# Will this change to a Trainium2 kernel pass its check?

The kernel runs 3 model parts in a row (dcn, ernie, nllbd) on the 8 cores of one Trainium2 chip. It is written with Tile and Bass and kept as a source tree under src/, which a build step joins into one file. The check builds it, runs it in the instruction-level simulator with the race detector on, and compares the outputs with a reference. The source before the change passes.

## The change

~~~diff
--- a/src/ernie/out.py
+++ b/src/ernie/out.py
@@ -1,4 +1,5 @@
 from src.common.matmul import accumulate
+from src.common.order import mark
 from src.common.shapes import BF16, F32, P
 def block(k, ex, b):
     nc, parts, mid, rows = k.nc, k.arena[f"ernie.d_all{b}"], k.arena[f"ernie.mid{b}"], k.arena[f"ernie.y{b}"]
@@ -7,7 +8,8 @@
     yT = k.tmp([P, 8, 2, 16], BF16, "yT")
     for odd in range(2):
         pick = lambda ap: ap.rearrange("p (c t two) -> p c t two", c=8, two=2)[:, :, :, odd]
-        nc.vector.tensor_add(yT[:, :, odd, :], pick(acc[:]), pick(mid[:]))
+        inst = nc.vector.tensor_add(yT[:, :, odd, :], pick(acc[:]), pick(mid[:]))
+    mark(k, f"out{b}", inst)
     yield
     ps = k.arena.bank("tp", [32, 8, P], BF16)
     for c in range(8):
--- a/src/ernie/plan.py
+++ b/src/ernie/plan.py
@@ -2,44 +2,48 @@
 from src.common.shapes import F32, P
 from src.common.stream import Load
 from src.ernie.config import BLOCKS, TOKENS
+START = ("nllbd.memory", "ernie.attn1", "tail1")
+ATTN = ("ernie.attn0", "ernie.attn1", "tail2")
+MIXED = ("ernie.attn0", "tail1", "tail2")
+MID = ("ernie.attn1", "tail2", "tail2")
+FFN = ("ernie.ffn0", "tail2", "tail3")
+OUT = ("ernie.ffn0", "tail3", "tail3")
 COLUMNS = [("ernie_g_a", 8), ("ernie_g_m", 8)]
 ROWS = []
 LOADS = [
-    Load("ernie.w_q", "ernie_w_q", (P, 8, 256), "dcn.cross1", "ernie.ffn0", after="c1"),
-    Load("ernie.w_k", "ernie_w_k", (P, 8, P), "dcn.cross1", "ernie.ffn0", after="c1"),
-    Load("ernie.w_v", "ernie_w_v", (P, 8, P), "dcn.cross1", "ernie.ffn0", after="c1"),
-    Load("ernie.w_o", "ernie_w_o", (P, 2, 1024), "dcn.cross1", "ernie.attn2", after="c1"),
-    Load("ernie.w_gate", "ernie_w_gate", (P, 8, 384), "ernie.attn0", "ernie.ffn2", after="qkv0"),
-    Load("ernie.w_up", "ernie_w_up", (P, 8, 384), "ernie.attn0", "ernie.ffn2", after="qkv0"),
-    Load("ernie.w_down", "ernie_w_down", (P, 3, 1024), "ernie.attn0", "ernie.ffn2", after="qkv0"),
+    Load("ernie.w_q", "ernie_w_q", (P, 8, 256), "dcn.cross1", "tail1", after="c1"),
+    Load("ernie.w_k", "ernie_w_k", (P, 8, P), "dcn.cross1", "tail1", after="c1"),
+    Load("ernie.w_v", "ernie_w_v", (P, 8, P), "dcn.cross1", "tail1", after="c1"),
+    Load("ernie.w_o", "ernie_w_o", (P, 2, 1024), "dcn.cross1", "tail2", after="c1"),
+    Load("ernie.w_gate", "ernie_w_gate", (P, 8, 384), "ernie.attn0", "tail3", after="qkv0"),
+    Load("ernie.w_up", "ernie_w_up", (P, 8, 384), "ernie.attn0", "tail3", after="qkv0"),
+    Load("ernie.w_down", "ernie_w_down", (P, 3, 1024), "ernie.attn0", "tail3", after="qkv0"),
 ]
-LAST = "ernie.out2"
-WOVEN = ("nllbd.memory", "ernie.attn0", "ernie.ffn0")
 BUFFERS = [b for load in LOADS for b in load.buffers()] + [
     Buf("ernie.angles", (P, 2, 6, 64), "start", "dcn.deep2"),
     *(Buf(f"ernie.angles{i}", (P, 6, 64, 2), "dcn.deep2", "dcn.deep2") for i in range(2)),
-    Buf("ernie.cos", (P, TOKENS), "dcn.deep2", "ernie.ffn0"),
-    Buf("ernie.sin", (P, TOKENS), "dcn.deep2", "ernie.ffn0"),
-    Buf("ernie.x", (P, 8, P), "dcn.hand", "ernie.mid2"),
-    Buf("ernie.kT", (P, TOKENS), "ernie.attn0", "ernie.attn2"),
-    Buf("ernie.v", (P, 6, P), "ernie.attn0", "ernie.attn2"),
+    Buf("ernie.cos", (P, TOKENS), "dcn.deep2", "tail1"),
+    Buf("ernie.sin", (P, TOKENS), "dcn.deep2", "tail1"),
+    Buf("ernie.x", (P, 8, P), "dcn.hand", "tail2"),
+    Buf("ernie.kT", (P, TOKENS), "nllbd.memory", "tail2"),
+    Buf("ernie.v", (P, 6, P), "nllbd.memory", "tail2"),
 ]
 for b in range(BLOCKS):
     BUFFERS += [
-        Buf(f"ernie.raw{b}", (P, 4, 256), WOVEN[b], WOVEN[b] if b == 2 else f"ernie.attn{b}"),
-        Buf(f"ernie.q{b}", (P, 2, 256), WOVEN[b], f"ernie.attn{b}"),
-        Buf(f"ernie.mix{b}", (P, 2, 256), f"ernie.attn{b}", f"ernie.attn{b}"),
-        *(Buf(f"ernie.probs{b}{h}", (P, 256 * b + 256), f"ernie.attn{b}", f"ernie.attn{b}") for h in range(2)),
-        *(Buf(f"ernie.probsT{b}{l}", (P, 2 * b + 2, 2, P), f"ernie.attn{b}", f"ernie.attn{b}") for l in range(2)),
-        Buf(f"ernie.in{b}", (P, 256), "dcn.hand", "ernie.ffn0"),
-        Buf(f"ernie.in_all{b}", (P, 8, 256), "dcn.hand", f"ernie.attn{b}"),
-        Buf(f"ernie.o_send{b}", (P, 8, 256), f"ernie.attn{b}", LAST if b else "ernie.ffn0"),
-        Buf(f"ernie.o_all{b}", (P, 8, 256), "dcn.hand", f"ernie.mid{b}"),
-        Buf(f"ernie.mid{b}", (P, 256), f"ernie.mid{b}", f"ernie.out{b}", F32),
-        Buf(f"ernie.h{b}", (P, 256), f"ernie.mid{b}", LAST),
-        Buf(f"ernie.h_all{b}", (P, 8, 256), "dcn.hand", f"ernie.ffn{b}"),
-        Buf(f"ernie.d_send{b}", (P, 8, 256), f"ernie.ffn{b}", LAST),
-        Buf(f"ernie.d_all{b}", (P, 8, 256), "dcn.hand", f"ernie.out{b}"),
-        Buf(f"ernie.y{b}", (32, 1024), f"ernie.out{b}", LAST),
+        Buf(f"ernie.in{b}", (P, 256), "dcn.hand", "tail1"),
+        Buf(f"ernie.in_all{b}", (P, 8, 256), "dcn.hand", START[b]),
+        Buf(f"ernie.raw{b}", (P, 4, 256), START[b], START[b]),
+        Buf(f"ernie.q{b}", (P, 2, 256), START[b], MIXED[b]),
+        *(Buf(f"ernie.probs{b}{h}", (P, 256 * b + 256), ATTN[b], MIXED[b]) for h in range(2)),
+        *(Buf(f"ernie.probsT{b}{l}", (P, 2 * b + 2, 2, P), ATTN[b], MIXED[b]) for l in range(2)),
+        Buf(f"ernie.mix{b}", (P, 2, 256), ATTN[b], MIXED[b]),
+        Buf(f"ernie.o_send{b}", (P, 8, 256), MIXED[b], FFN[b]),
+        Buf(f"ernie.o_all{b}", (P, 8, 256), "dcn.hand", MID[b]),
+        Buf(f"ernie.mid{b}", (P, 256), MID[b], OUT[b], F32),
+        Buf(f"ernie.h{b}", (P, 256), MID[b], "tail1" if b == 0 else "tail3"),
+        Buf(f"ernie.h_all{b}", (P, 8, 256), "dcn.hand", FFN[b]),
+        Buf(f"ernie.d_send{b}", (P, 8, 256), FFN[b], "tail2" if b == 0 else "tail3"),
+        Buf(f"ernie.d_all{b}", (P, 8, 256), "dcn.hand", OUT[b]),
+        Buf(f"ernie.y{b}", (32, 1024), OUT[b], "tail2" if b == 0 else "tail3"),
     ]
 
--- a/src/main.py
+++ b/src/main.py
@@ -19,7 +19,7 @@
 def tile_stack_dcn_ernie_nllbd_kernel(tc, ins, outs):
     last = ORDER[-1][-1]
     bufs = BUFFERS + consts.buffers(last)
-    bufs += Vectors.buffers("early", "start", "dcn.x", last) + Vectors.buffers("late", "ernie.attn1", "ernie.attn1", last)
+    bufs += Vectors.buffers("early", "start", "dcn.x", last) + Vectors.buffers("late", "ernie.attn1", "ernie.ffn0", last)
     with (
         tc.sbuf_pool(name="arena", bufs=1) as sbuf,
         tc.sbuf_pool(name="work", bufs=2) as work,
--- a/src/nllbd/flow.py
+++ b/src/nllbd/flow.py
@@ -1,18 +1,12 @@
 from src.nllbd import attn_out, cross_attn, ffn, out, self_attn
-def layer(k, ex, at):
-    at("nllbd.self")
+def layer(k, ex):
     yield from self_attn.mix(k, ex)
     yield
-    at("nllbd.self_out")
     yield from attn_out.add(k, ex, "o", "nllbd.mix_all", "nllbd.x", "nllbd.x1")
-    at("nllbd.cross")
     yield from cross_attn.mix(k, ex)
     yield
-    at("nllbd.cross_out")
     yield from attn_out.add(k, ex, "co", "nllbd.cmix_all", "nllbd.x1", "nllbd.x2")
-    at("nllbd.ffn")
     yield from ffn.partial(k, ex)
     yield
-    at("nllbd.out")
     yield from out.output(k, ex)
 
--- a/src/nllbd/plan.py
+++ b/src/nllbd/plan.py
@@ -8,38 +8,38 @@
 EARLY_COLUMNS = [("nllbd_b_ck", 1)]
 EARLY_ROWS = [[("nllbd_b_cv", 0)]]
 LOADS = [
-    Load("nllbd.mem", "nllbd_mem", (P, 3, 1024), "ernie.attn0", "ernie.attn0", after="qkv0"),
-    Load("nllbd.w_ck", "nllbd_w_ck", (P, 8, P), "ernie.attn0", "ernie.attn1", after="qkv0"),
-    Load("nllbd.w_cv", "nllbd_w_cv", (P, 8, P), "ernie.attn0", "ernie.attn1", after="qkv0"),
-    Load("nllbd.w_q", "nllbd_w_q", (P, 8, P), "ernie.attn0", "nllbd.self", after="qkv0"),
-    Load("nllbd.w_k", "nllbd_w_k", (P, 8, P), "ernie.attn0", "nllbd.self", after="qkv0"),
-    Load("nllbd.w_v", "nllbd_w_v", (P, 8, P), "ernie.attn0", "nllbd.self", after="qkv0"),
-    Load("nllbd.w_o", "nllbd_w_o", (P, 8, P), "ernie.attn0", "nllbd.self_out", after="qkv0"),
-    Load("nllbd.w_cq", "nllbd_w_cq", (P, 8, P), "ernie.attn0", "nllbd.cross", after="qkv0"),
-    Load("nllbd.w_co", "nllbd_w_co", (P, 8, P), "ernie.attn0", "nllbd.cross_out", after="qkv0"),
-    Load("nllbd.w_up", "nllbd_w_up", (P, 8, 512), "ernie.ffn0", "nllbd.ffn", after="ffn0"),
-    Load("nllbd.w_down", "nllbd_w_down", (P, 4, 1024), "ernie.ffn0", "nllbd.ffn", after="ffn0"),
+    Load("nllbd.mem", "nllbd_mem", (P, 3, 1024), "ernie.attn0", "ernie.ffn0", after="qkv0"),
+    Load("nllbd.w_ck", "nllbd_w_ck", (P, 8, P), "ernie.attn0", "ernie.ffn0", after="qkv0"),
+    Load("nllbd.w_cv", "nllbd_w_cv", (P, 8, P), "ernie.attn0", "ernie.ffn0", after="qkv0"),
+    Load("nllbd.w_q", "nllbd_w_q", (P, 8, P), "ernie.attn0", "tail2", after="qkv0"),
+    Load("nllbd.w_k", "nllbd_w_k", (P, 8, P), "ernie.attn0", "tail2", after="qkv0"),
+    Load("nllbd.w_v", "nllbd_w_v", (P, 8, P), "ernie.attn0", "tail2", after="qkv0"),
+    Load("nllbd.w_o", "nllbd_w_o", (P, 8, P), "ernie.attn0", "tail2", after="qkv0"),
+    Load("nllbd.w_cq", "nllbd_w_cq", (P, 8, P), "ernie.attn0", "tail3", after="qkv0"),
+    Load("nllbd.w_co", "nllbd_w_co", (P, 8, P), "ernie.attn0", "tail3", after="qkv0"),
+    Load("nllbd.w_up", "nllbd_w_up", (P, 8, 512), "ernie.out0", "tail3", after="out0"),
+    Load("nllbd.w_down", "nllbd_w_down", (P, 4, 1024), "ernie.out0", "tail3", after="out0"),
 ]
 BUFFERS = [b for load in LOADS for b in load.buffers()] + [
-    Buf("nllbd.memT", (P, 8, MEMORY), "nllbd.memory", "ernie.attn1"),
-    Buf("nllbd.kcT", (P, MEMORY), "nllbd.memory", "nllbd.cross"),
-    Buf("nllbd.vc", (P, 3, P), "nllbd.memory", "nllbd.cross"),
-    Buf("nllbd.x", (P, 1024), "dcn.hand", "nllbd.self_out"),
-    Buf("nllbd.q", (P, 2, N), "nllbd.memory", "nllbd.cross"),
-    Buf("nllbd.mix", (P, N), "nllbd.self", "nllbd.self_out"),
-    Buf("nllbd.mix_all", (P, 8, N), "dcn.hand", "nllbd.self_out"),
-    Buf("nllbd.o", (N, P), "nllbd.self_out", "nllbd.self_out"),
-    Buf("nllbd.o_all", (N, 8, P), "dcn.hand", "nllbd.self_out"),
-    Buf("nllbd.x1", (N, 1024), "nllbd.self_out", "nllbd.cross_out", F32),
-    Buf("nllbd.cmix", (P, N), "nllbd.cross", "nllbd.cross_out"),
-    Buf("nllbd.cmix_all", (P, 8, N), "dcn.hand", "nllbd.cross_out"),
-    Buf("nllbd.co", (N, P), "nllbd.cross_out", "nllbd.cross_out"),
-    Buf("nllbd.co_all", (N, 8, P), "dcn.hand", "nllbd.cross_out"),
-    Buf("nllbd.x2", (N, 1024), "nllbd.cross_out", "nllbd.out", F32),
-    Buf("nllbd.part", (N, 8, P), "nllbd.ffn", "nllbd.out"),
-    Buf("nllbd.part_all", (N, 8, P), "dcn.hand", "nllbd.out"),
-    Buf("nllbd.sum", (N, P), "nllbd.out", "nllbd.out", F32),
-    Buf("nllbd.sum_all", (N, 8, P), "dcn.hand", "nllbd.out", F32),
-    Buf("nllbd.y", (N, 1024), "nllbd.out", "nllbd.out"),
+    Buf("nllbd.memT", (P, 8, MEMORY), "ernie.attn1", "ernie.ffn0"),
+    Buf("nllbd.kcT", (P, MEMORY), "ernie.attn1", "tail3"),
+    Buf("nllbd.vc", (P, 3, P), "ernie.attn1", "tail3"),
+    Buf("nllbd.x", (P, 1024), "dcn.hand", "tail2"),
+    Buf("nllbd.q", (P, 2, N), "tail1", "tail3"),
+    Buf("nllbd.mix", (P, N), "tail1", "tail3"),
+    Buf("nllbd.mix_all", (P, 8, N), "dcn.hand", "tail2"),
+    Buf("nllbd.o", (N, P), "tail1", "tail3"),
+    Buf("nllbd.o_all", (N, 8, P), "dcn.hand", "tail2"),
+    Buf("nllbd.x1", (N, 1024), "tail1", "tail3", F32),
+    Buf("nllbd.cmix", (P, N), "tail2", "tail3"),
+    Buf("nllbd.cmix_all", (P, 8, N), "dcn.hand", "tail3"),
+    Buf("nllbd.co", (N, P), "tail2", "tail3"),
+    Buf("nllbd.co_all", (N, 8, P), "dcn.hand", "tail3"),
+    Buf("nllbd.x2", (N, 1024), "tail2", "tail3", F32),
+    Buf("nllbd.part", (N, 8, P), "tail3", "tail3"),
+    Buf("nllbd.part_all", (N, 8, P), "dcn.hand", "tail3"),
+    Buf("nllbd.sum", (N, P), "tail3", "tail3", F32),
+    Buf("nllbd.sum_all", (N, 8, P), "dcn.hand", "tail3", F32),
+    Buf("nllbd.y", (N, 1024), "tail3", "tail3"),
 ]
 
--- a/src/schedule.py
+++ b/src/schedule.py
@@ -11,10 +11,8 @@
 from src.nllbd import flow as nllbd
 from src.nllbd import memory
 ORDER = [
-    ("start", "dcn.x"), ("dcn.deep1",), ("dcn.deep2",), ("dcn.cross1",), ("dcn.out",), ("dcn.hand",), ("nllbd.memory",), ("ernie.attn0",),
-    ("ernie.attn1", "ernie.mid0"), ("ernie.ffn0", "ernie.mid1"),
-    ("ernie.attn2", "ernie.out0", "ernie.ffn1", "ernie.mid2", "ernie.out1", "ernie.ffn2", "ernie.out2", "nllbd.self", "nllbd.self_out",
-     "nllbd.cross", "nllbd.cross_out", "nllbd.ffn", "nllbd.out"),
+    ("start", "dcn.x"), ("dcn.deep1",), ("dcn.deep2",), ("dcn.cross1",), ("dcn.out",), ("dcn.hand",), ("nllbd.memory",),
+    ("ernie.attn0",), ("ernie.attn1",), ("ernie.ffn0", "ernie.out0"), ("tail1",), ("tail2",), ("tail3",),
 ]
 def _start(k):
     k.nc.scalar.preload_act_table_set("natural_log_exp_and_others")
@@ -66,23 +64,23 @@
         )
         _second_block(k, ex, w)
         _third_block(k, ex, w)
-        w.add(n=nllbd.layer(k, ex, at))
-        w.play("am am am aq aq A O")
+        w.add(n=nllbd.layer(k, ex))
+        w.play("A O")
         at("ernie.attn1")
         k.late.load(k.nc.sync)
-        w.play("q Q b m b M x b X b B T")
+        w.play("qq m xX Q mm bb f")
+        at("ernie.ffn0")
+        k.late.turn()
+        w.play("ff F M bbb pP")
+        at("ernie.out0")
         hand.gather(k, ex, 0)
-        k.late.turn()
-        w.play("f")
-        at("ernie.ffn0")
-        w.play("ff r fffF rr R y Y")
+        w.play("B T n rr n rr n R n cc n y n Y c n cc n C gg n")
         hand.gather(k, ex, 1)
-        w.play("pP")
+        w.play("u n u n U n gg n gg n zG n Z")
         hand.gather(k, ex, 2)
-        at("ernie.out0")
-        w.play("cc n g n c n n c n c n gg C n uu U g n g n n g n n G n Z n")
+        w.play("v n vv n v n s vv SV n")
         hand.gather(k, ex, 3)
-        w.play("s S n vv n v n v n vv V n h H N")
+        w.play("hH N")
         w.finish()
 def _second_block(k, ex, w):
     w.add(
~~~

## Review

The change rewrites buffer lifetimes in src/ernie/plan.py and src/nllbd/plan.py, the range of the late vectors in src/main.py, the order of phases and the weave string in src/schedule.py. How does src/schedule.py build the weave and where does it call at()?

~~~text
$ cat -n src/schedule.py | sed -n '1,80p'
1	from src.common import consts
2	from src.common.exchange import opened
3	from src.common.fibers import Weave, run
4	from src.common.shapes import BF16
5	from src.dcn import cross, deep, hand
6	from src.dcn import out as dcn_out
7	from src.dcn import x as dcn_x
8	from src.ernie import attention, attn_out, ffn, mid, qkv, rope
9	from src.ernie import out as ernie_out
10	from src.ernie.config import BLOCKS
11	from src.nllbd import flow as nllbd
12	from src.nllbd import memory
13	ORDER = [
14	    ("start", "dcn.x"), ("dcn.deep1",), ("dcn.deep2",), ("dcn.cross1",), ("dcn.out",), ("dcn.hand",), ("nllbd.memory",), ("ernie.attn0",),
15	    ("ernie.attn1", "ernie.mid0"), ("ernie.ffn0", "ernie.mid1"),
16	    ("ernie.attn2", "ernie.out0", "ernie.ffn1", "ernie.mid2", "ernie.out1", "ernie.ffn2", "ernie.out2", "nllbd.self", "nllbd.self_out",
17	     "nllbd.cross", "nllbd.cross_out", "nllbd.ffn", "nllbd.out"),
18	]
19	def _start(k):
20	    k.nc.scalar.preload_act_table_set("natural_log_exp_and_others")
21	    k.stream.advance("start")
22	    dcn_x.load_die(k)
23	    k.vec.load(k.nc.scalar)
24	    rope.load(k)
25	    k.stream.advance("dcn.x")
26	    consts.build(k)
27	    dcn_x.load_own(k)
28	def _dcn(k, at):
29	    received = [k.arena[f"dcn.{n}"][:] for n in ("z_all", "part_all0", "part_all1")]
30	    with opened(k, len(received), received, dies_only=True) as ex:
31	        dcn_x.turn_die(k)
32	        k.vec.turn()
33	        cross.first(k, ex)
34	        at("dcn.deep1")
35	        deep.first(k)
36	        dcn_x.turn_own(k)
37	        deep.second(k, ex)
38	        rope.tables(k)
39	        cross.begin(k)
40	        dcn_out.gain(k)
41	        run(cross.second(k))
42	        at("dcn.cross1")
43	        for half in range(2):
44	            deep.reduce(k, half)
45	        return dcn_out.output(k, cross.third(k))
46	def _received(k):
47	    names = ["nllbd.x"] + [f"nllbd.{n}_all" for n in ("mix", "o", "cmix", "co", "part", "sum")]
48	    names += [f"ernie.{n}_all{b}" for n in ("in", "o", "h", "d") for b in range(BLOCKS)]
49	    return [k.arena[n][:] for n in names] + [t[:, :] for t in (*k.y0_all, *k.y1_all)]
50	def _layers(k, at, ss):
51	    k.y0_all = [k.nc.dram_tensor(f"y0_all{j}", [256, 1024], BF16) for j in range(hand.PIECES)]
52	    k.y1_all = [k.nc.dram_tensor(f"y1_all{b}", [256, 1024], BF16) for b in range(BLOCKS)]
53	    at("dcn.hand")
54	    with opened(k, len(_received(k)), _received(k)) as ex:
55	        hand.send(k, ex, ss)
56	        at("nllbd.memory")
57	        run(qkv.block(k, 0))
58	        at("ernie.attn0")
59	        w = Weave(
60	            m=memory.keys_values(k),
61	            a=attention.block(k, 0),
62	            o=attn_out.block(k, ex, 0),
63	            x=mid.block(k, ex, 0),
64	            f=ffn.block(k, ex, 0),
65	            p=ernie_out.block(k, ex, 0),
66	        )
67	        _second_block(k, ex, w)
68	        _third_block(k, ex, w)
69	        w.add(n=nllbd.layer(k, ex, at))
70	        w.play("am am am aq aq A O")
71	        at("ernie.attn1")
72	        k.late.load(k.nc.sync)
73	        w.play("q Q b m b M x b X b B T")
74	        hand.gather(k, ex, 0)
75	        k.late.turn()
76	        w.play("f")
77	        at("ernie.ffn0")
78	        w.play("ff r fffF rr R y Y")
79	        hand.gather(k, ex, 1)
80	        w.play("pP")
~~~

Each of the letters in w.play drives a generator of a Weave, and at() marks the phases between plays. What do the rest of the file and its at helper, with _second_block and _third_block, contain?

~~~text
$ cat -n src/schedule.py | sed -n '80,150p'
80	        w.play("pP")
81	        hand.gather(k, ex, 2)
82	        at("ernie.out0")
83	        w.play("cc n g n c n n c n c n gg C n uu U g n g n n g n n G n Z n")
84	        hand.gather(k, ex, 3)
85	        w.play("s S n vv n v n v n vv V n h H N")
86	        w.finish()
87	def _second_block(k, ex, w):
88	    w.add(
89	        q=qkv.block(k, 1),
90	        b=attention.block(k, 1),
91	        t=attn_out.block(k, ex, 1),
92	        y=mid.block(k, ex, 1),
93	        g=ffn.block(k, ex, 1),
94	        s=ernie_out.block(k, ex, 1),
95	    )
96	def _third_block(k, ex, w):
97	    w.add(
98	        r=qkv.block(k, 2),
99	        c=attention.block(k, 2),
100	        u=attn_out.block(k, ex, 2),
101	        z=mid.block(k, ex, 2),
102	        v=ffn.block(k, ex, 2),
103	        h=ernie_out.block(k, ex, 2),
104	    )
105	def run_all(k):
106	    at = lambda stage: k.stream.advance(stage)
107	    with k.tc.manual_schedule():
108	        _start(k)
109	        _layers(k, at, _dcn(k, at))
~~~

The imports at line 3 of src/schedule.py name src.common.fibers. How does Weave there treat a small letter, a capital letter, a generator that is exhausted, and finish?

~~~text
$ cat -n src/common/fibers.py | sed -n '1,60p'
1	class Weave:
2	    def __init__(self, **fibers):
3	        self.fibers, self.done = fibers, set()
4	    def add(self, **fibers):
5	        assert not self.fibers.keys() & fibers.keys()
6	        self.fibers.update(fibers)
7	    def play(self, pattern):
8	        for letter in pattern.replace(" ", ""):
9	            name = letter.lower()
10	            assert name not in self.done, f"fiber {name} is over"
11	            if letter.isupper():
12	                run(self.fibers[name])
13	                self.done.add(name)
14	            elif next(self.fibers[name], self) is self:
15	                self.done.add(name)
16	    def finish(self):
17	        for name in self.fibers.keys() - self.done:
18	            assert next(self.fibers[name], self) is self, f"fiber {name} has steps left"
19	def run(*fibers):
20	    for fiber in fibers:
21	        for _ in fiber:
22	            pass
~~~

Weave.play, lines 7 to 15: a capital runs a fiber to its end, a small letter makes one step, and a letter after the end raises an assertion. How does the arena in src/common/arena.py turn phases into addresses and what guards reuse?

~~~text
$ cat -n src/common/arena.py | sed -n '1,71p'
1	from dataclasses import dataclass
2	from src.common.shapes import BANK, BF16, nbytes
3	ARENA_BYTES = 176 * 1024
4	RESTS = (4, 3, 2, 1, 0)
5	RINGS = {
6	    "acc": (0, 1, 2, 3),
7	    "rows": (4, 5, 0, 1),
8	    "score": (0, 1, 2, 3),
9	    "wide": (0, 2),
10	    "dense": (4, 5),
11	    "tp": (6, 7),
12	    "aux": (6, 7),
13	}
14	@dataclass(frozen=True)
15	class Buf:
16	    name: str
17	    shape: tuple
18	    first: str
19	    last: str
20	    dtype: object = BF16
21	    @property
22	    def size(self):
23	        return -(-nbytes(self.shape, self.dtype) // 32) * 32
24	def _slack(placed, lo, hi, first, last):
25	    slack = 99
26	    for o, size, f, l in placed:
27	        if o < hi and lo < o + size:
28	            gap = max(first - l, f - last)
29	            if gap <= 0:
30	                return None
31	            slack = min(slack, gap)
32	    return slack
33	def _place(bufs, at, limit, rest):
34	    placed, out = [], {}
35	    for b in bufs:
36	        first, last = at[b.first], at[b.last]
37	        assert first <= last, b
38	        spots = []
39	        for o in sorted({0} | {o + size for o, size, _, _ in placed}):
40	            slack = _slack(placed, o, o + b.size, first, last)
41	            if slack is not None:
42	                spots.append((o + b.size > limit, -min(slack, rest), o))
43	        out[b.name] = min(spots)[2]
44	        placed.append((out[b.name], b.size, first, last))
45	    return out, max(bufs, key=lambda b: out[b.name] + b.size)
46	def solve(bufs, order, limit=ARENA_BYTES, rounds=60):
47	    at = {s: i for i, stages in enumerate(order) for s in stages}
48	    for rest in RESTS:
49	        todo = sorted(bufs, key=lambda b: (-b.size, at[b.first], b.name))
50	        for _ in range(rounds):
51	            out, top = _place(todo, at, limit, rest)
52	            if out[top.name] + top.size <= limit:
53	                return out
54	            todo.remove(top)
55	            todo.insert(0, top)
56	    raise AssertionError(f"the arena is too small: {top.name} ends at {out[top.name] + top.size}")
57	class Arena:
58	    def __init__(self, sbuf, psum, bufs, order):
59	        self.sbuf, self.psum = sbuf, psum
60	        self.bufs = {b.name: b for b in bufs}
61	        self.offsets = solve(bufs, order)
62	        self.tiles, self.turn = {}, {}
63	    def __getitem__(self, name):
64	        if name not in self.tiles:
65	            b = self.bufs[name]
66	            self.tiles[name] = self.sbuf.tile(list(b.shape), b.dtype, offset=self.offsets[name], name=name.replace(".", "_"))
67	        return self.tiles[name]
68	    def bank(self, ring, shape, dtype):
69	        i = self.turn[ring] = self.turn.get(ring, -1) + 1
70	        starts = RINGS[ring]
71	        return self.psum.tile(list(shape), dtype, offset=starts[i % len(starts)] * BANK, name=f"{ring}{i}")
~~~

The new plan names tail1, tail2 and tail3 in ORDER, while the new schedule shows no at call for them. How does the stream's advance use the phases and the after marks?

~~~text
$ cat -n src/common/stream.py | sed -n '1,45p'
1	from dataclasses import dataclass
2	from src.common.arena import Buf
3	from src.common.order import wait_for
4	RING = 16
5	@dataclass(frozen=True)
6	class Load:
7	    name: str
8	    source: str
9	    shape: tuple
10	    at: str
11	    last: str
12	    parts: int = 1
13	    after: str = ""
14	    first: int = 0
15	    def buffers(self):
16	        p, chunks, width = self.shape
17	        return [Buf(f"{self.name}.{i}", (p, chunks // self.parts, width), self.at, self.last) for i in range(self.parts)]
18	class Weight:
19	    def __init__(self, k, load):
20	        self.tiles = [k.arena[b.name] for b in load.buffers()]
21	        self.step = load.shape[1] // load.parts
22	    def __getitem__(self, at):
23	        rows, c, columns = at
24	        return self.tiles[c // self.step][rows, c % self.step, columns]
25	class Stream:
26	    def __init__(self, k, loads):
27	        self.k, self.loads, self.count = k, {x.name: x for x in loads}, 0
28	        self.ring = [k.tc.alloc_semaphore(f"stream{i}") for i in range(RING)]
29	    def weight(self, name):
30	        return Weight(self.k, self.loads[name])
31	    def advance(self, stage):
32	        for load in self.loads.values():
33	            if load.at == stage:
34	                self._issue(load)
35	    def _issue(self, load):
36	        k = self.k
37	        src = k.ins[load.source].rearrange("(c p) n -> p c n", p=load.shape[0])
38	        step = load.shape[1] // load.parts
39	        for i, buf in enumerate(load.buffers()):
40	            dst, sem = k.arena[buf.name], self.ring[self.count % RING]
41	            self.count += 1
42	            with k.tc.tile_critical(name=f"load_{self.count}", done={(sem, 16): [dst[:]]}) as section:
43	                k.nc.sync.dma_start(out=dst[:], in_=src[:, load.first + step * i : load.first + step * (i + 1), :]).then_inc(sem, 16)
44	            if load.after:
45	                wait_for(k, section, load.after)
~~~

The addresses come from lifetimes over ORDER. How does src/main.py join the plans, the vectors and the arena, and what is the last phase used for?

~~~text
$ cat -n src/main.py | sed -n '1,32p'
1	from src.common import consts
2	from src.common.arena import ARENA_BYTES, Arena
3	from src.common.kernel import Kernel
4	from src.common.stream import Stream
5	from src.common.vectors import Vectors
6	from src.dcn import config as dcn_config
7	from src.dcn import plan as dcn_plan
8	from src.ernie import config as ernie_config
9	from src.ernie import plan as ernie_plan
10	from src.nllbd import config as nllbd_config
11	from src.nllbd import plan as nllbd_plan
12	from src.schedule import ORDER, run_all
13	def input_shard_spec():
14	    return dcn_config.SHARDS | ernie_config.SHARDS | nllbd_config.SHARDS
15	EARLY_COLUMNS = dcn_plan.COLUMNS + ernie_plan.COLUMNS + nllbd_plan.EARLY_COLUMNS
16	EARLY_ROWS = dcn_plan.ROWS + nllbd_plan.EARLY_ROWS
17	LOADS = dcn_plan.LOADS + ernie_plan.LOADS[:4] + nllbd_plan.LOADS[:3] + ernie_plan.LOADS[4:] + nllbd_plan.LOADS[3:]
18	BUFFERS = dcn_plan.BUFFERS + ernie_plan.BUFFERS + nllbd_plan.BUFFERS
19	def tile_stack_dcn_ernie_nllbd_kernel(tc, ins, outs):
20	    last = ORDER[-1][-1]
21	    bufs = BUFFERS + consts.buffers(last)
22	    bufs += Vectors.buffers("early", "start", "dcn.x", last) + Vectors.buffers("late", "ernie.attn1", "ernie.attn1", last)
23	    with (
24	        tc.sbuf_pool(name="arena", bufs=1) as sbuf,
25	        tc.sbuf_pool(name="work", bufs=2) as work,
26	        tc.psum_pool(name="banks", bufs=1) as psum,
27	    ):
28	        k = Kernel(tc, ins, outs, Arena(sbuf, psum, bufs, ORDER), work)
29	        k.vec = Vectors(k, "early", EARLY_COLUMNS, EARLY_ROWS)
30	        k.late = Vectors(k, "late", nllbd_plan.COLUMNS, nllbd_plan.ROWS)
31	        k.stream = Stream(k, LOADS)
32	        run_all(k)
~~~

The arena can give one byte range to two tiles when their phases in ORDER do not meet, and tail1 to tail3 are only named as lifetimes. Where another tile shares its bytes, a tile's real first and last use should fit its phases, since the first write on shared bytes waits for the older tile's last use. The letters o, t and u play attn_out. Which tiles and yields does src/ernie/attn_out.py have, and when does it send o_send?

~~~text
$ cat -n src/ernie/attn_out.py | sed -n '1,16p'
1	from src.common.matmul import accumulate
2	from src.common.shapes import F32, P
3	from src.ernie.config import HEADS
4	def block(k, ex, b):
5	    w, mixT, send = k.weight("ernie.w_o"), k.arena[f"ernie.mix{b}"], k.arena[f"ernie.o_send{b}"]
6	    out = send[:].rearrange("p s (m l i) -> p m s l i", m=8, l=2)
7	    for m in range(0, 8, 2):
8	        acc = k.arena.bank("dense", [P, 2, 256], F32)
9	        for j in range(2):
10	            accumulate(k, acc[:, j, :], [(w[:, h, P * (m + j) : P * (m + j + 1)], mixT[:, h, :]) for h in range(HEADS)])
11	        move = k.nc.scalar.copy if m % 4 else k.nc.vector.tensor_copy
12	        for j in range(2):
13	            move(out[:, m + j], acc[:, j, :].rearrange("p (l s i) -> p s l i", l=2, s=8))
14	        if m < 6:
15	            yield
16	    ex.scatter(k.arena[f"ernie.o_all{b}"][:], send[:])
~~~

The gathers for pieces 0 to 3 moved relative to the fibers. Which tiles does hand.gather in src/dcn/hand.py use?

~~~text
$ cat -n src/dcn/hand.py | sed -n '1,23p'
1	from src.common.matmul import turn_chunks
2	from src.common.norms import inverse_root
3	from src.common.shapes import ALU, F32, P
4	from src.common.store import store_rows
5	from src.ernie.config import BLOCKS, EPS
6	PIECES = 4
7	def send(k, ex, ss):
8	    nc, y, scale = k.nc, k.arena["dcn.y"], k.tmp([P, 1], F32, "rstd")
9	    inverse_root(k, scale[:], ss[:, :1], 1.0 / 1024, EPS)
10	    hn = k.arena["dcn.normed"]
11	    nc.vector.tensor_scalar(out=hn[:], in0=y[:], scalar1=scale[:], scalar2=None, op0=ALU.mult)
12	    ps = turn_chunks(k, hn, P, 8)
13	    gain = k.vec.column("ernie_g_a").unsqueeze(2).to_broadcast([P, 8, 32])
14	    for b in range(BLOCKS):
15	        at = slice(32 * (b + 1), 32 * (b + 2))
16	        h = k.arena[f"ernie.in{b}"]
17	        nc.vector.tensor_mul(h[:].rearrange("p (c t) -> p c t", c=8), ps[:, :, at], gain)
18	        ex.gather(k.arena[f"ernie.in_all{b}"][:], h[:])
19	    ps = turn_chunks(k, y, P, 8)
20	    nc.scalar.copy(k.arena["ernie.x"][:], ps[:])
21	def gather(k, ex, j):
22	    ex.gather(k.y0_all[j][:, :], k.arena["dcn.y"][32 * j : 32 * (j + 1), :], "R q f -> S (R q) f")
23	    store_rows(k, k.outs[0], k.y0_all[j], j)
~~~

What lifetimes does src/dcn/plan.py give, above all for tiles read by hand.gather after the layers begin?

~~~text
$ cat -n src/dcn/plan.py | sed -n '1,41p'
1	from src.common.arena import Buf
2	from src.common.shapes import F32, P
3	from src.common.stream import Load
4	COLUMNS = [("dcn_b_c0", 2), ("dcn_b_d1", 4), ("dcn_b_d2", 8)]
5	ROWS = [[("dcn_b_c1", 0)], [("dcn_b_c2", 0)], [("dcn_b_d3", 0)], [("dcn_b_n", 0)], [("dcn_g_n", 0)]]
6	LOADS = [
7	    Load("dcn.w_c0", "dcn_w_c0", (P, 8, 256), "start", "dcn.deep1"),
8	    Load("dcn.w_d1", "dcn_w_d1", (P, 8, 512), "dcn.x", "dcn.deep1", parts=2),
9	    Load("dcn.w_d2", "dcn_w_d2", (P, 4, 1024), "dcn.x", "dcn.deep2"),
10	    Load("dcn.w_c1", "dcn_w_c1", (P, 8, 1024), "dcn.x", "dcn.cross1", parts=2),
11	    Load("dcn.w_c2", "dcn_w_c2", (P, 8, 1024), "dcn.deep1", "dcn.out", parts=2, after="z"),
12	    Load("dcn.w_d3", "dcn_w_d3", (P, 8, 1024), "dcn.deep1", "dcn.out", parts=2),
13	]
14	BUFFERS = [b for load in LOADS for b in load.buffers()] + [
15	    Buf("dcn.x", (P, 1024), "start", "dcn.out"),
16	    Buf("dcn.xT", (P, 8, P), "start", "dcn.cross1"),
17	    Buf("dcn.z", (P, 4, 256), "dcn.deep1", "dcn.out"),
18	    Buf("dcn.z_all", (P, 4, 256), "start", "dcn.cross1"),
19	    *(Buf(f"dcn.x_die{b}", (P, 1024), "start", "dcn.x") for b in range(4)),
20	    Buf("dcn.xT_die", (P, 8, 512), "dcn.x", "dcn.deep1"),
21	    Buf("dcn.h1T", (P, 4, 512), "dcn.deep1", "dcn.deep2"),
22	    Buf("dcn.part0", (P, 4, 512), "dcn.deep2", "dcn.out"),
23	    Buf("dcn.part1", (P, 4, 512), "dcn.deep2", "dcn.out"),
24	    Buf("dcn.part_all0", (P, 4, 512), "start", "dcn.out"),
25	    Buf("dcn.part_all1", (P, 4, 512), "start", "dcn.out"),
26	    Buf("dcn.h2T", (P, 8, P), "dcn.out", "dcn.out"),
27	    Buf("dcn.x1", (P, 1024), "dcn.cross1", "dcn.cross1", F32),
28	    Buf("dcn.x2", (P, 1024), "dcn.cross1", "dcn.out", F32),
29	    Buf("dcn.x3", (P, 1024), "dcn.out", "dcn.out", F32),
30	    Buf("dcn.gain", (P, 1024), "dcn.cross1", "dcn.out"),
31	    Buf("dcn.x1T", (P, 8, P), "dcn.cross1", "dcn.cross1"),
32	    Buf("dcn.normed", (P, 1024), "dcn.hand", "dcn.hand"),
33	    Buf("dcn.sum", (P, 512), "dcn.out", "dcn.out", F32),
34	    *(Buf(f"dcn.c1{n}", (P, 512), "dcn.cross1", "dcn.cross1", F32) for n in range(2)),
35	    *(Buf(f"dcn.c2{n}", (P, 512), "dcn.out", "dcn.out", F32) for n in range(2)),
36	    *(Buf(f"dcn.x2b{n}", (P, 512), "dcn.cross1", "dcn.cross1") for n in range(2)),
37	    *(Buf(f"dcn.x2T{n}", (P, 4, P), "dcn.cross1", "dcn.cross1") for n in range(2)),
38	    *(Buf(f"dcn.xn{n}", (P, 512), "dcn.out", "dcn.out", F32) for n in range(2)),
39	    Buf("dcn.junk", (P, 512), "dcn.out", "dcn.out"),
40	    Buf("dcn.y", (P, 1024), "dcn.out", "ernie.out0"),
41	]
~~~

src/dcn/plan.py line 40 ends dcn.y at ernie.out0; the new ORDER puts that stage in slot 9, while hand.gather (src/dcn/hand.py 22) reads dcn.y for pieces 1 to 3 in what the plans call tail2 and tail3. Open hazard: a tail tile on its bytes. Which pages in docs speak of a tile at a fixed offset, overlap and slot release under a manual schedule?

~~~text
$ grep -rnE 'offset=|overlapping|manual_schedule|deadlock' docs
(library or docs, not printed)
~~~

The documentation grep pointed to docs/trainium-docs/programming-models/02-tile.md lines 48 to 65 on tile offsets. What happens there when an older tile is read after a tile on its bytes has been written?

~~~text
$ cat -n docs/trainium-docs/programming-models/02-tile.md | sed -n '44,68p'
(library or docs, not printed)
~~~

The same page has a section on the manual schedule at line 184. What does it say of an order in which an instruction waits for something later on its own engine?

~~~text
$ cat -n docs/trainium-docs/programming-models/02-tile.md | sed -n '180,206p'
(library or docs, not printed)
~~~

The offset page says the first write on shared bytes waits for the older tiles' last use, and under the manual schedule an instruction whose pool slot is freed only by a later instruction on its own engine stops the compile as a deadlock. That makes dcn.y, read until gather 3, the chief hazard. Not shown, and still open: the exact offset of dcn.y, since the solver's repair rounds were not worked through to the end.

## Verdict

1. The change renames slots of ORDER: ernie.out0 moves from the final slot to slot 9, before tail1, tail2 and tail3. No at() call is needed for the tails; they are lifetimes.
2. The w_up and w_down loads wait on out0, which the first p step marks before at("ernie.out0").
3. src/dcn/plan.py line 40 is untouched and ends dcn.y at ernie.out0. Before, that was the last slot, so nothing started after it. Now _slack in src/common/arena.py allows tail tiles on its 1024*2 = 2048 bytes, while hand.gather reads dcn.y for pieces 0 to 3 up to just before "hH N".
4. The Tile page read says a first write on shared bytes waits for the older tile's last use, here gather 3. Its send follows, in written order, the scatters of T and U, which need the tail tiles. A tail1 or tail2 tile there can close a cycle, and the build would then stop with a deadlock.
5. Open: the final offsets were not derived; such a placement is likely, not proven.

Forecast: deadlock.

## The check

~~~text
tile_stack_dcn_ernie_nllbd.py: 45 modules, 1248 lines
E   concourse.bass_interp.DeadlockException: Deadlock detected!
E   Tile ernie_raw2_2132 (needed by I-2151, InstTensorCopy from src/ernie/qkv.py:16) is waiting for a slot of tag 'offset=23360 bytes=2048 bufs=1 align_bytes=32' of pool 'arena' (bufs=1); all of that tag's slots are held by dcn_y_1335.
E   If the tiles on a line above must be live at the same time, raise bufs= for their tag or give some of them another tag.
E   If tiles on the same bytes must be live at the same time, give one of them other bytes, for example with offset= or a larger ring window.
Core 0 deadlocked waiting for tile slot ernie_raw2_2132 (space=SB, bytes=262144, tag=Some("offset=23360 bytes=2048 bufs=1 align_bytes=32_arena_95")) in I-2151
(cores stuck: [0]; every core's waits and its program are in check.log)
1 failed
~~~

## Finding the cause

The message answers the open question: ernie_raw2 was placed at offset 23360 on bytes held by dcn_y_1335, so the cycle is the one over dcn.y. Does ending dcn.y at tail3 in src/dcn/plan.py line 40 let the arena solve and the build finish?

The message says that tile ernie_raw2, first written by the copy at src/ernie/qkv.py 16, waits for bytes at offset 23360 held by dcn_y. src/dcn/plan.py 40 ends dcn.y at ernie.out0. The new ORDER in src/schedule.py moves ernie.out0 from the last slot to slot 9, before tail1, so _slack in src/common/arena.py lets raw2, which lives in START[2] = tail1, lie on dcn.y. Yet hand.gather in src/dcn/hand.py 22 reads dcn.y for pieces 1, 2 and 3 after the r steps that write raw2. The first write of raw2 waits for gather 3; gather 3 is written after fiber v, whose input needs attention on block 2, which needs raw2. The manual schedule keeps that order, so nothing can move.

~~~diff
--- a/src/dcn/plan.py
+++ b/src/dcn/plan.py
@@ -37,6 +37,6 @@
     *(Buf(f"dcn.x2T{n}", (P, 4, P), "dcn.cross1", "dcn.cross1") for n in range(2)),
     *(Buf(f"dcn.xn{n}", (P, 512), "dcn.out", "dcn.out", F32) for n in range(2)),
     Buf("dcn.junk", (P, 512), "dcn.out", "dcn.out"),
-    Buf("dcn.y", (P, 1024), "dcn.out", "ernie.out0"),
+    Buf("dcn.y", (P, 1024), "dcn.out", "tail3"),
 ]
 
~~~

With dcn.y kept to tail3 no tail tile can lie on it, so this deadlock should go. The arena likely still solves, since the tail slots hold less than slot 9. The build and run then likely pass; the weak point is another lifetime that the first deadlock hid.

~~~text
tile_stack_dcn_ernie_nllbd.py: 45 modules, 1248 lines
Relative error of output 0 in the simulator: 3.261e-03
Relative error of output 1 in the simulator: 4.745e-03
Relative error of output 2 in the simulator: 5.923e-03
1 passed
~~~

## Why

src/dcn/plan.py line 40 ended dcn.y at ernie.out0. In src/schedule.py the new ORDER moved ernie.out0 from the last slot to the one before tail1, so the arena could place ernie.raw2, which starts at tail1, on the bytes of dcn.y. The r steps come before hand.gather reads dcn.y for pieces 1, 2 and 3, and gather 3 is written after fiber v, the ffn of block 2, which depends on raw2. The build stopped: ernie_raw2 waited at offset 23360 for the slot held by dcn_y. With only the end of dcn.y set to tail3, the check passed.

To carry away: in both passing versions the last stage of dcn.y stood in the final slot of ORDER; in the failing one it stood before tail1, while later gathers still read the tile.

Read before the verdict: src/schedule.py:1-80, src/schedule.py:80-150, src/common/fibers.py:1-60, src/common/arena.py:1-71, src/common/stream.py:1-45, src/main.py:1-32, src/ernie/attn_out.py:1-16, src/dcn/hand.py:1-23, src/dcn/plan.py:1-41, docs/trainium-docs/programming-models/02-tile.md:44-68, docs/trainium-docs/programming-models/02-tile.md:180-206.
